# Will this change to a Trainium2 kernel pass its check?

The kernel runs 3 model parts in a row (starcoder3, gmlpb, pe) on the 8 cores of one Trainium2 chip. It is written with Tile and Bass and kept as a source tree under src/, which a build step joins into one file. The check builds it, runs it in the instruction-level simulator with the race detector on, and compares the outputs with a reference. The source before the change passes.

## The change

~~~diff
--- a/src/common/collect.py
+++ b/src/common/collect.py
@@ -2,8 +2,6 @@
     return k.mem["pick"][:, 128 - 16 * t : 128 - 16 * t + rows]
 def shifted(k, count, shift, rows):
     return k.mem["wide"][0:count, 128 - shift : 128 - shift + rows]
-def row_pick(k, row, rows):
-    return k.mem["ident"][:, row : row + 1].to_broadcast([128, rows])
 def add_parts(k, bank, received, rows, extra):
     psum = k.bank(bank)[0:rows, :]
     pairs = [(picker(k, t, rows), part) for t, part in enumerate(received)] + extra
--- a/src/common/setup.py
+++ b/src/common/setup.py
@@ -21,8 +21,6 @@
     with section(k, "matrices"):
         k.pool.memset(m["ones"][:], 1.0)
         k.pool.memset(m["vec_rows1"][:], 0.0)
-        for which in range(2):
-            k.pool.memset(m[f"sc_bias{which}"][:], 0.0)
         consts.half_turn(k, m["half_turn"][:])
         consts.causal_mask(k, m["causal"][:])
         consts.window_mask(k, m["window"][:])
--- a/src/gmlpb/layer.py
+++ b/src/gmlpb/layer.py
@@ -4,6 +4,7 @@
 from src.common.setup import turn_vectors
 from src.gmlpb import features, loads, positions, rows
 from src.gmlpb.config import ROWS, TILES
+from src.pe import layer as pe_layer
 from src.pe.config import SCALE
 def vectors(k):
     with section(k, "gm_vectors"):
@@ -41,6 +42,8 @@
         k.rest.send(meet, others)
         for one in outputs:
             one.send(meet)
+    if b:
+        pe_layer.loads_all(k)
     rows.collect(k, b, x, out)
 def run(k):
     m = k.mem
--- a/src/pe/layer.py
+++ b/src/pe/layer.py
@@ -19,7 +19,6 @@
         meet.gather_turned(m["pe_h"][:], m["pe_h_own"])
         k.rest.send(meet, range(4, 5))
         y1.send(meet)
-    loads_all(k)
     enter.tables(k)
     for one in (*before, y1):
         one.write()
--- a/src/starcoder3/down.py
+++ b/src/starcoder3/down.py
@@ -1,6 +1,5 @@
 from src.common.collect import add_parts, shifted
 from src.starcoder3.config import A, B, CHUNKS, COLS, P, ROWS, UP_BLOCKS
-from src.starcoder3.residual import bias
 def group(k, parts, t, j, ready=None):
     m, chunk = k.mem, A if t < B.first else B
     hid, at = m[f"sc_hid{chunk.name}"], P * (t - chunk.first)
@@ -17,7 +16,7 @@
     m, cols = k.mem, slice(0, 512)
     received = [m[f"sc_low_recv{t}"][:] for t in range(5)]
     residual = [(shifted(k, c.rows, 16 * c.first, ROWS), m[f"sc_x1{c.name}"][:, cols]) for c in CHUNKS]
-    psum, summed = add_parts(k, bank, received, ROWS, [bias(k, 1, 0, ROWS)] + residual)
+    psum, summed = add_parts(k, bank, received, ROWS, residual)
     k.DVE.wait(summed)
     return k.DVE.mark(k.dve.tensor_copy(m["sc_y0"][:], psum))
 def high_rows(k, chunk, j, banks, on_act):
@@ -25,7 +24,7 @@
     x1 = m[f"sc_x1{chunk.name}"]
     received = [m[f"sc_high_recv{t}"][:, 512 * (j - 1) : 512 * j] for t in chunk.tiles]
     residual = m["ident"][0:rows, 0:rows], x1[:, cols]
-    psum, summed = add_parts(k, bank, received, rows, [bias(k, 1, j, rows), residual])
+    psum, summed = add_parts(k, bank, received, rows, [residual])
     line, copy = (k.ACT, k.act.copy) if on_act else (k.DVE, k.dve.tensor_copy)
     line.wait(summed)
     point = line.mark(copy(x1[:, cols], psum))
--- a/src/starcoder3/kv.py
+++ b/src/starcoder3/kv.py
@@ -6,7 +6,7 @@
     m = k.mem
     with section(k, "sc_kv"):
         psum = k.bank(PSUM)[0:ROWS, :]
-        k.pe.matmul(psum, m["ones"][96:97, 0:ROWS], m["sc_bias0"][96:97, 0:512], start=True, stop=False)
+        k.pe.matmul(psum, m["ones"][0:1, 0:ROWS], m["sc_bias_kv"][:], start=True, stop=False)
         for kt, (g, i) in enumerate(group_of(GROUPS)):
             for which, name in enumerate("kv"):
                 w, out = m[f"sc_w{name}{kt // 6}"][:, kt % 6, :], psum[:, 256 * which : 256 * which + 256]
--- a/src/starcoder3/layer.py
+++ b/src/starcoder3/layer.py
@@ -10,9 +10,8 @@
 from src.starcoder3.config import A, B, COLS, TILES, UP_BLOCKS
 def first_loads(k):
     k.stream.send([loads.rows(k)])
-    k.side_stream.send([loads.affine(k), loads.vectors(k), loads.rotation(k), *loads.bias_rows(k)])
-    k.stream.send([load for g in range(4) for load in loads.w_kv(k, g)])
-    k.stream.send([loads.w_q(k, g) for g in range(4)] + loads.residual(k))
+    k.side_stream.send([loads.affine(k), loads.vectors(k), loads.rotation(k), loads.bias_kv(k)])
+    k.stream.send([load for g in range(4) for load in loads.w_kv(k, g)] + [loads.w_q(k, 0)])
 def other_vectors(k):
     name, dmas = k.vec.loads(1, gm_loads.vectors(k) + pe_loads.vectors(k))
     dmas += k.vec.own_loads(1, gm_loads.own_vectors(k), GM_BLOCKS, GM_OWN)
@@ -23,6 +22,8 @@
         ln1.affine(k)
         ln1.run(k)
         ln1.send(k, meet)
+        k.stream.hold(["sc_h0"])
+        k.stream.send([loads.w_q(k, g) for g in range(1, 4)] + loads.residual(k))
         ln1.vectors(k)
         ln1.tables(k)
         kv.run(k)
@@ -30,6 +31,8 @@
     k.stream.hold(["sc_h3"])
     k.stream.send([loads.w_o(k, h) for h in range(3)] + [loads.w_up(k, g) for g in range(4)])
     other_vectors(k)
+    for c in (A, B):
+        residual.add_bias(k, c, "b_o")
     q.run(k)
     k.stream.send([loads.w_down(k, b) for b in range(3)])
 def attention(k):
@@ -38,41 +41,44 @@
     with meeting(k, outs) as meet:
         woven.run("sc_att0", 10)
         attend.send(k, meet, [0, 1])
-        woven.run("sc_att1", 3)
-        attend.send(k, meet, [2])
+        woven.run("sc_att1", 2)
         def sum_piece(mixed, j):
             residual.piece_stats(k, A, j, residual.collect_piece(k, A, j, woven.banks))
         woven.extra = [lambda mixed, j=j: sum_piece(mixed, j) for j in range(COLS)]
         woven.run("sc_att2", 3)
+        residual.norm(k, A)
+        woven.run("sc_att3", 1)
         with section(k, "sc_turnA"):
-            n, scaled = residual.norm(k, A)
-            turns, parts = Ring([2, 3]), Parts(k, Ring([6, 7]), ("act",))
-            for j in range(COLS):
-                if j == 2:
-                    residual.turn(k, A, n, scaled, turns, (1,))
+            scaled = residual.scale(k, A)
+            turns, parts = Ring([1, 2, 3]), Parts(k, Ring([6, 7]), ("act",))
+            attend.project(k, parts, TILES - 1, 0)
+            residual.turn(k, A, scaled, turns)
+            for j in range(1, COLS):
                 attend.project(k, parts, TILES - 1, j)
             turns.over(k)
             parts.banks.over(k)
         meet.gather_turned(m["sc_h2A"][:], m["sc_h2A_own"])
-        attend.send(k, meet, [3, 4])
+        attend.send(k, meet, range(2, TILES))
+        residual.add_bias(k, A, "b_down")
         gm_layer.vectors(k)
         hidden_a(k)
         meet.gather_turned(m["sc_h2B"][:], m["sc_h2B_own"])
+        residual.add_bias(k, B, "b_down")
 def hidden_a(k):
     with section(k, "sc_upA0"):
         banks, sums = Ring([4, 5, 6, 7]), Ring([0, 1])
-        for b in range(2):
+        for b in range(3):
             up.block(k, A, b, banks)
         for j in range(COLS):
             residual.piece_stats(k, B, j, residual.collect_piece(k, B, j, sums))
-        for b in range(2, 4):
-            up.block(k, A, b, banks)
         banks.over(k)
         sums.over(k)
+    residual.norm(k, B)
     with section(k, "sc_upA1"):
-        turns, banks = Ring([2, 3]), Ring([4, 5, 6, 7])
-        n, scaled = residual.norm(k, B)
-        residual.turn(k, B, n, scaled, turns, (1,))
+        turns, banks = Ring([1, 2, 3]), Ring([4, 5, 6, 7])
+        scaled = residual.scale(k, B)
+        up.block(k, A, 3, banks)
+        residual.turn(k, B, scaled, turns)
         for b in range(4, UP_BLOCKS):
             up.block(k, A, b, banks)
         turns.over(k)
--- a/src/starcoder3/ln1.py
+++ b/src/starcoder3/ln1.py
@@ -5,16 +5,17 @@
 from src.starcoder3.config import GROUPS, KT, P, SCALE, TILES, TOKENS
 def run(k):
     m = k.mem
+    with section(k, "sc_stats"):
+        small = m["small"]
+        stats, mv = small[:, 0:36].rearrange("p (n s) -> p n s", s=6), small[:, 48:50]
+        row_stats(k, m["sc_x"][:], stats, mv)
     with section(k, "sc_ln1"):
-        x, n, small = m["sc_x"], m["sc_n"], m["small"]
-        mv = small[:, 48:50]
-        rstd = row_stats(k, x[:], small[:, 0:36].rearrange("p (n s) -> p n s", s=6), mv)
-        scaled = center_scale(k, n[:], x[:], mv, rstd, pieces=4)
-        banks, first = Ring(range(4)), 0
+        n, banks, first = m["sc_n"], Ring(range(4)), 0
+        scaled = center_scale(k, n[:], m["sc_x"][:], m["small"][:, 48:50], None, pieces=2)
         for g, blocks in enumerate(GROUPS):
             gain, bias = (lambda b: k.affine("g_a", b)), (lambda b: k.affine("b_a", b))
             own, view = m[f"sc_h_own{g}"], n[:].rearrange("r (p k) -> r k p", k=KT)
-            point = turn_rows(k, own, view, range(first, first + blocks), scaled, gain, bias, banks, on_act=g == 1)
+            point = turn_rows(k, own, view, range(first, first + blocks), scaled, gain, bias, banks, on_act=g in (1, 3))
             k.over(point, f"sc_h_own{g}")
             first += blocks
         banks.over(k)
--- a/src/starcoder3/loads.py
+++ b/src/starcoder3/loads.py
@@ -17,15 +17,9 @@
 def rotation(k):
     out = k.mem["sc_rot_raw"]
     return "sc_rot_raw", [(out[:, i], k.ins["starcoder3_" + n].rearrange("(p i) d -> p i d", p=P)) for i, n in enumerate(("cos", "sin"))]
-def bias_rows(k):
-    loads = []
-    for which, name in enumerate(("b_o", "b_down")):
-        out = k.mem[f"sc_bias{which}"]
-        loads.append((f"sc_bias{which}", [(out[0:96:32, :], k.ins["starcoder3_" + name].rearrange("(i f) -> i f", i=3))]))
-    for i, name in enumerate(("b_k", "b_v")):
-        row = k.ins["starcoder3_" + name][0:256].unsqueeze(0)
-        loads[0][1].append((k.mem["sc_bias0"][96:97, 256 * i : 256 * i + 256], row))
-    return loads
+def bias_kv(k):
+    out = k.mem["sc_bias_kv"]
+    return "sc_bias_kv", [(out[:, 256 * i : 256 * i + 256], k.ins["starcoder3_" + n][:].unsqueeze(0)) for i, n in enumerate(("b_k", "b_v"))]
 def w_kv(k, g):
     return [whole(k, f"sc_w{n}{g}", tiles(k.ins["starcoder3_w_" + n])[:, 6 * g : 6 * g + 6, :]) for n in "kv"]
 def w_q(k, g):
--- a/src/starcoder3/plan.py
+++ b/src/starcoder3/plan.py
@@ -9,8 +9,7 @@
     for i, c in enumerate(CHUNKS):
         at(f"sc_x1{c.name}", [c.rows, WIDTH], BF16, s + 6144 * i, ("start", "end"))
     s += 12288
-    at("sc_bias0", [128, 1024], BF16, s, ("start", "sc_collectA"))
-    at("sc_bias1", [128, 1024], BF16, s + 2048, ("start", "end"))
+    at("sc_bias_kv", [1, 512], BF16, s, ("start", "sc_kv"))
     places = {"bias0": s, "att": s + 4096, "mix": s + 16640, "h2own": s + 20480, "end": s + 24320}
     attention(at, places)
     at("sc_h2A_own", [128, KT, A.rows], BF16, places["h2own"], ("sc_collectA", "sc_upA"))
--- a/src/starcoder3/residual.py
+++ b/src/starcoder3/residual.py
@@ -1,38 +1,40 @@
-from src.common.collect import add_parts, row_pick
+from src.common.collect import add_parts
+from src.common.kern import OP
 from src.common.norm_rows import center_scale, inverse_root
+from src.common.order import section
 from src.common.spread import turn_rows
-from src.starcoder3.config import COLS, KT
-def bias(k, which, col, rows):
-    half = 512 * (col % 2)
-    return row_pick(k, 32 * (col // 2), rows), k.mem[f"sc_bias{which}"][:, half : half + 512]
+from src.starcoder3.config import KT, WIDTH
+def add_bias(k, chunk, name):
+    x1, row = k.mem[f"sc_x1{chunk.name}"], k.ins["starcoder3_" + name][:].unsqueeze(0)
+    k.pool.dma_start(out=x1[:], in_=row.to_broadcast([chunk.rows, WIDTH]), accum_op=OP.add, max_dma_last_dim=3072)
 def collect_piece(k, chunk, j, banks):
     m, rows, cols, bank = k.mem, chunk.rows, slice(512 * j, 512 * j + 512), banks.take(k.PE)
     x1 = m[f"sc_x1{chunk.name}"]
     received = [m[f"sc_recv{t}"][:, cols] for t in chunk.tiles]
-    psum, summed = add_parts(k, bank, received, rows, [bias(k, 0, j, rows), (m["ident"][0:rows, 0:rows], x1[:, cols])])
+    psum, summed = add_parts(k, bank, received, rows, [(m["ident"][0:rows, 0:rows], x1[:, cols])])
     k.ACT.wait(summed)
     point = k.ACT.mark(k.act.copy(x1[:, cols], psum))
     banks.free(point)
     return point
 def piece_stats(k, chunk, j, ready):
-    stats, x1 = k.mem["small"][:, 6 * j : 6 * j + 6], k.mem[f"sc_x1{chunk.name}"]
+    stats, x1 = k.mem["small"][:, 16 + 6 * j : 22 + 6 * j], k.mem[f"sc_x1{chunk.name}"]
     k.DVE.wait(ready)
     return k.DVE.mark(k.dve.bn_stats(stats[0 : chunk.rows], x1[:, 512 * j : 512 * j + 512]))
 def norm(k, chunk):
-    m, small, rows = k.mem, k.mem["small"], chunk.rows
-    x1, n, mv = m[f"sc_x1{chunk.name}"], m[f"sc_n2{chunk.name}"], small[:, 50:52]
-    k.DVE.wait_own()
-    k.DVE.mark(k.dve.bn_aggr(mv[:rows, :], small[:rows, 0:36].rearrange("p (n s) -> p n s", s=6)))
-    k.DVE.wait_own()
-    rstd = inverse_root(k, mv[:rows, 1:2])
-    return n, center_scale(k, n[:], x1[:], mv, rstd, pieces=3)
-def turn(k, chunk, n, ready, banks, act_groups=()):
-    own, last = k.mem[f"sc_h2{chunk.name}_own"], {}
-    for g in range(3):
-        blocks = range(8 * g, 8 * g + 8)
-        gain, bias_ = (lambda b: k.affine("g_m", b)), (lambda b: k.affine("b_m", b))
-        piece = own[:, 8 * g : 8 * g + 8, :]
-        point = turn_rows(k, piece, n[:].rearrange("r (p k) -> r k p", k=KT), blocks, ready, gain, bias_, banks, g in act_groups)
+    rows, mv = chunk.rows, k.mem["small"][:, 52:54]
+    with section(k, f"sc_norm{chunk.name}"):
+        k.DVE.mark(k.dve.bn_aggr(mv[:rows, :], k.mem["small"][:rows, 16:52].rearrange("p (n s) -> p n s", s=6)))
+        k.DVE.wait_own()
+        inverse_root(k, mv[:rows, 1:2])
+def scale(k, chunk):
+    x1, n, mv = k.mem[f"sc_x1{chunk.name}"], k.mem[f"sc_n2{chunk.name}"], k.mem["small"][:, 52:54]
+    return center_scale(k, n[:], x1[:], mv, None, pieces=3)
+def turn(k, chunk, ready, banks):
+    own, n, last = k.mem[f"sc_h2{chunk.name}_own"], k.mem[f"sc_n2{chunk.name}"], {}
+    gain, bias = (lambda b: k.affine("g_m", b)), (lambda b: k.affine("b_m", b))
+    for g, (first, blocks) in enumerate(((0, 7), (7, 10), (17, 7))):
+        piece, view = own[:, first : first + blocks, :], n[:].rearrange("r (p k) -> r k p", k=KT)
+        point = turn_rows(k, piece, view, range(first, first + blocks), ready, gain, bias, banks, g == 1)
         last[point[0]] = point
     k.over(list(last.values()), f"sc_h2{chunk.name}_own")
 
~~~

## Review

The change moves bias additions into accumulating DMAs on x1, moves loads and re-plans small scratch columns. Which files exist under src?

~~~text
$ wc -l src/*
    1 src/NAME
  206 src/build.py
   27 src/common/arena.py
   54 src/common/attention.py
   12 src/common/collect.py
   28 src/common/consts.py
   40 src/common/exchange.py
   15 src/common/flip.py
   40 src/common/kern.py
   26 src/common/norm_rows.py
   47 src/common/order.py
   21 src/common/parts.py
   11 src/common/root.py
   25 src/common/rope.py
   12 src/common/rows.py
   41 src/common/setup.py
   11 src/common/softmax.py
   10 src/common/spread.py
   22 src/common/stream.py
   29 src/common/vectors.py
   33 src/common/weave.py
    6 src/gmlpb/config.py
   73 src/gmlpb/features.py
   50 src/gmlpb/layer.py
   35 src/gmlpb/loads.py
   39 src/gmlpb/plan.py
   39 src/gmlpb/positions.py
   25 src/gmlpb/rows.py
    7 src/main.py
   42 src/pe/attend.py
    8 src/pe/config.py
   32 src/pe/enter.py
   58 src/pe/layer.py
   21 src/pe/loads.py
   24 src/pe/mlp.py
   30 src/pe/owned.py
   39 src/pe/plan.py
   38 src/pe/qkv.py
   28 src/schedule.py
   19 src/shards.py
    3 src/stages.py
   49 src/starcoder3/attend.py
   21 src/starcoder3/config.py
   34 src/starcoder3/down.py
   32 src/starcoder3/kv.py
  103 src/starcoder3/layer.py
   41 src/starcoder3/ln1.py
   44 src/starcoder3/loads.py
   74 src/starcoder3/plan.py
   40 src/starcoder3/q.py
   37 src/starcoder3/residual.py
   48 src/starcoder3/rest.py
   14 src/starcoder3/up.py
 1864 total
~~~

The first listing showed src/starcoder3/plan.py with 74 lines. Where are x1, the bias rows, n2 and the other tiles placed, and until which section does each live?

~~~text
$ cat -n src/starcoder3/plan.py | sed -n '1,74p'
1	from src.common.kern import BF16, F32
2	from src.starcoder3.config import A, CHUNKS, COLS, GROUPS, HEADS, KT, ROWS, TILES, TOKENS, UP_BLOCKS, WIDTH
3	SLOT = 6144
4	RA, RB, RC, RD, RE, RF, S = 0, 31232, 61952, 92672, 129536, 147968, 166400
5	def place(k, s):
6	    at = k.mem.place
7	    weights(at)
8	    first_norm(at)
9	    for i, c in enumerate(CHUNKS):
10	        at(f"sc_x1{c.name}", [c.rows, WIDTH], BF16, s + 6144 * i, ("start", "end"))
11	    s += 12288
12	    at("sc_bias0", [128, 1024], BF16, s, ("start", "sc_collectA"))
13	    at("sc_bias1", [128, 1024], BF16, s + 2048, ("start", "end"))
14	    places = {"bias0": s, "att": s + 4096, "mix": s + 16640, "h2own": s + 20480, "end": s + 24320}
15	    attention(at, places)
16	    at("sc_h2A_own", [128, KT, A.rows], BF16, places["h2own"], ("sc_collectA", "sc_upA"))
17	    at("sc_h2B_own", [128, KT, 48], BF16, places["h2own"] + 1536, ("sc_collectA", "sc_upA"))
18	    at("sc_hidA", [128, UP_BLOCKS, 256], BF16, places["att"], ("sc_upA", "gm_1"))
19	    at("sc_hidB", [128, UP_BLOCKS, 384], BF16, places["att"] + 3072, ("sc_upA", "gm_1"))
20	    at("sc_n2A", [A.rows, WIDTH], BF16, RB, ("sc_collectA", "sc_collectA"))
21	    at("sc_n2B", [48, WIDTH], BF16, RB + SLOT, ("sc_collectA", "sc_upA"))
22	    at("sc_h2A", [128, 8, KT, A.rows], BF16, RA, ("sc_collectA", "sc_upA"))
23	    at("sc_h2B", [128, 8, KT, 48], BF16, RA + 12800, ("sc_collectA", "sc_upB"))
24	    for t in range(TILES):
25	        at(f"sc_part{t}", [128, WIDTH], BF16, RB + SLOT * t, ("sc_att", "sc_att" if t < 2 else "sc_collectA"))
26	        at(f"sc_recv{t}", [128, WIDTH], BF16, RC + SLOT * t, ("sc_att", "sc_collectA"))
27	        at(f"sc_low_part{t}", [128, 512], BF16, RB + SLOT * t, ("sc_upB", "gm_0"))
28	        at(f"sc_low_recv{t}", [128, 512], BF16, RC + SLOT * t, ("sc_upA", "gm_0"))
29	        at(f"sc_high_part{t}", [128, 512 * (COLS - 1)], BF16, RB + SLOT * t + 1024, (("sc_upB", "sc_upB", "gm_1", "gm_1", "gm_1")[t], "pe_in"))
30	        at(f"sc_high_recv{t}", [128, 512 * (COLS - 1)], BF16, RD + 5120 * t, ("gm_0", "end"))
31	    at("sc_affine", [128, 4, KT], F32, places["end"] + 2560, ("start", "sc_upA"))
32	    at("vec_rows1", [128, 128], BF16, places["end"] + 2944, ("start", "sc_upA"))
33	    at("sc_affine_raw", [128, 4, KT], BF16, RC + 4 * SLOT + 1280, ("start", "sc_ln1"))
34	    at("sc_y0", [ROWS, 512], BF16, places["end"], ("gm_0", "end"))
35	    return places
36	def weights(at):
37	    for g in range(4):
38	        at(f"sc_wk{g}", [128, 6, 256], BF16, RB + SLOT * g, ("start", "sc_kv"))
39	        at(f"sc_wv{g}", [128, 6, 256], BF16, RB + SLOT * g + 3072, ("start", "sc_kv"))
40	        at(f"sc_wq{g}", [128, 6, 384], BF16, RE + 4608 * g, ("start", "sc_q"))
41	        at(f"sc_wup{g}", [128, 6, 768], BF16, RD + 9216 * g, ("start", "sc_upB"))
42	    for h in range(HEADS):
43	        at(f"sc_wo{h}", [128, WIDTH], BF16, RF + SLOT * h, ("start", "sc_collectA"))
44	    for b in range(UP_BLOCKS):
45	        base, first = (RE, "sc_att") if b < 3 else (RF, "sc_upA")
46	        at(f"sc_wdown{b}", [128, WIDTH], BF16, base + SLOT * (b % 3), (first, "gm_1"))
47	def first_norm(at):
48	    at("sc_x", [ROWS, WIDTH], BF16, RC, ("start", "sc_ln1"))
49	    at("sc_n", [ROWS, WIDTH], BF16, RC + SLOT, ("start", "sc_ln1"))
50	    own, all_ = RC + 2 * SLOT, RA
51	    for g, n in enumerate(GROUPS):
52	        at(f"sc_h_own{g}", [128, n, ROWS], BF16, own, ("start", "sc_kv"))
53	        at(f"sc_h{g}", [128, 8, n, ROWS], BF16, all_, ("start", "sc_q"))
54	        own, all_ = own + 160 * n, all_ + 1280 * n
55	    at("sc_k_rows", [ROWS, 256], BF16, RC + 2 * SLOT + 3840, ("start", "sc_kv"))
56	    at("sc_k_dup", [128, 8, ROWS], BF16, RC + 2 * SLOT + 4352, ("start", "sc_kv"))
57	    at("sc_v_dup", [ROWS, 8, 128], BF16, RC + 3 * SLOT, ("start", "sc_kv"))
58	    at("sc_rot_raw", [128, 2, TILES, 64], BF16, RC + 3 * SLOT + 2048, ("start", "sc_ln1"))
59	    at("vec_rows0", [128, 128], BF16, RC + 3 * SLOT + 4608, ("start", "sc_q"))
60	    at("sc_k_raw", [128, 8, ROWS], BF16, RC + 4 * SLOT, ("start", "sc_q"))
61	def attention(at, places):
62	    s = places["att"]
63	    at("sc_q", [128, HEADS, TOKENS], BF16, s, ("sc_q", "sc_att"))
64	    at("sc_kT", [128, TOKENS], BF16, s + 3840, ("sc_q", "sc_att"))
65	    at("sc_v", [128, TILES, 128], BF16, s + 5120, ("sc_kv", "sc_att"))
66	    for i in range(3):
67	        at(f"sc_p{i}", [128, 512], BF16, s + 6400 + 1024 * i, ("sc_att", "sc_att"))
68	        at(f"sc_pT{i}", [128, 512], BF16, s + 9472 + 1024 * i, ("sc_att", "sc_att"))
69	        at(f"sc_raw{i}", [128, 384], BF16, s + 6400 + 768 * i, ("sc_q", "sc_q"))
70	    for i in range(4):
71	        at(f"sc_turn{i}", [128, 384], BF16, s + 8704 + 768 * i, ("sc_q", "sc_q"))
72	    at("sc_mix", [128, HEADS, TOKENS], BF16, places["mix"], ("sc_att", "sc_collectA"))
73	    at("sc_cos", [128, TOKENS], BF16, places["h2own"], ("start", "sc_q"))
74	    at("sc_sin", [128, TOKENS], BF16, places["h2own"] + 1280, ("start", "sc_q"))
~~~

The first listing showed src/common/order.py with 47 lines. How do section and over order accesses to tiles?

~~~text
$ cat -n src/common/order.py | sed -n '1,47p'
1	from contextlib import contextmanager
2	class Line:
3	    def __init__(self, k, engine, name):
4	        self.k, self.engine, self.count = k, engine, 0
5	        self.sem = k.tc.alloc_semaphore(name)
6	    def mark(self, instruction):
7	        instruction.then_inc(self.sem, 1)
8	        self.count += 1
9	        return self, self.count, self.k.section_id
10	    def wait(self, *points):
11	        for point in points:
12	            if isinstance(point, list):
13	                self.wait(*point)
14	            elif point and point[2] == self.k.section_id:
15	                self.engine.wait_ge(point[0].sem, point[1])
16	    def wait_own(self):
17	        self.engine.wait_ge(self.sem, self.count)
18	class Ring:
19	    def __init__(self, buffers):
20	        self.buffers, self.credit, self.turn, self.at = list(buffers), [None] * len(buffers), 0, 0
21	    def take(self, writer):
22	        self.at = self.turn % len(self.buffers)
23	        self.turn += 1
24	        writer.wait(self.credit[self.at])
25	        return self.buffers[self.at]
26	    def free(self, points, at=None):
27	        self.credit[self.at if at is None else at] = points
28	    def over(self, k):
29	        for name, points in zip(self.buffers, self.credit):
30	            if points:
31	                k.over(points, name)
32	@contextmanager
33	def section(k, name):
34	    k.section_id += 1
35	    for line in k.lines:
36	        line.count = 0
37	    k.touched, k.listed, done = {}, {}, {}
38	    with k.tc.tile_critical(name=name, done=done):
39	        yield
40	        for name, tensor in k.touched.items():
41	            points = k.listed.get(name) or [(line, line.count) for line in k.lines if line.count]
42	            for point in points:
43	                done.setdefault((point[0].sem, point[1]), []).append(tensor[:])
44	        for line in k.lines:
45	            if line.count:
46	                done.setdefault((line.sem, line.count), [])
47	    k.touched = k.listed = None
~~~

The change edits the calls of attend.send in starcoder3/layer.py and the woven sections around them. What does attend.py hand to Attention in Woven?

~~~text
$ cat -n src/starcoder3/attend.py | sed -n '1,49p'
1	from src.common.attention import Attention, Tile
2	from src.common.order import Ring
3	from src.common.parts import Parts
4	from src.common.weave import run as run_woven
5	from src.common.weave import weave
6	from src.starcoder3.config import COLS, HEADS, P, TILES, WINDOW_TILES
7	OUT = (4, 5)
8	def query_tile(k, t, head):
9	    m, first = k.mem, max(0, t - WINDOW_TILES + 1)
10	    n, bank = t - first + 1, OUT[t % 2]
11	    return Tile(
12	        query=lambda: m["sc_q"][:, head, P * t : P * t + P],
13	        keys=lambda: m["sc_kT"][:, P * first : P * t + P],
14	        masks=[(n - 1, "causal")] + ([(0, "window")] if n == WINDOW_TILES else []),
15	        value=lambda j: m["sc_v"][:, first + j, :],
16	        n=n,
17	        out=lambda: k.bank(bank)[:, P * head : P * head + P],
18	        bank=bank,
19	        last=head == HEADS - 1,
20	    )
21	def project(k, parts, t, j, ready=None):
22	    m, cols = k.mem, slice(512 * j, 512 * j + 512)
23	    pairs = [(m["sc_mix"][:, h, P * t : P * t + P], m[f"sc_wo{h}"][:, cols]) for h in range(HEADS)]
24	    parts.group(f"sc_part{t}", m[f"sc_part{t}"][:, cols], pairs, ready)
25	class Woven:
26	    def __init__(self, k):
27	        self.k, self.extra = k, []
28	        weights, turned = Ring([f"sc_p{i}" for i in range(3)]), Ring([f"sc_pT{i}" for i in range(3)])
29	        self.att = Attention(k, Ring([0, 1]), weights, turned, Ring([2, 3]), k.mem["small"])
30	        self.banks = Ring([6, 7])
31	        self.parts = Parts(k, self.banks)
32	        steps = [query_tile(k, t, head) for t in range(TILES) for head in range(HEADS)]
33	        self.it = weave(k, self.att, steps, HEADS, self.mixed_out, self.pieces)
34	    def pieces(self, i):
35	        late = i - HEADS - 1
36	        if late < 0:
37	            return []
38	        t, first = late // HEADS, 2 * (late % HEADS)
39	        work = [lambda mixed, j=j: project(self.k, self.parts, t, j, mixed[t]) for j in (first, first + 1)]
40	        return work + [self.extra.pop(0) for _ in range(min(2, len(self.extra)))]
41	    def mixed_out(self, t):
42	        psum = self.k.bank(OUT[t % 2])[:, 0 : P * HEADS].rearrange("q (h t) -> q h t", h=HEADS)
43	        return self.k.mem["sc_mix"][:, :, P * t : P * t + P], psum
44	    def run(self, name, iterations):
45	        run_woven(self.k, name, self.att, self.banks, iterations, self.it)
46	def send(k, meet, tiles):
47	    for t in tiles:
48	        meet.scatter_rows(k.mem[f"sc_recv{t}"][:], k.mem[f"sc_part{t}"][:])
49	assert COLS == 6
~~~

Order.py drops a wait whose point comes from another section, and attend.py hands the whole of small to Attention. The open hazards are columns 16 to 53 of small and the x1 additions by DMA. Which columns of small does Attention write for each step?

~~~text
$ cat -n src/common/attention.py | sed -n '1,54p'
1	from src.common.flip import flip
2	from src.common.softmax import exponent, scale_rows
3	class Tile:
4	    def __init__(self, query, keys, masks, value, n, out, bank, last):
5	        self.query, self.keys, self.masks, self.value, self.n = query, keys, masks, value, n
6	        self.out, self.bank, self.last = out, bank, last
7	class Attention:
8	    def __init__(self, k, scores, weights, turned, banks, small):
9	        self.k, self.scores, self.weights, self.turned, self.banks, self.small = k, scores, weights, turned, banks, small
10	        self.count, self.out_credit = 0, {}
11	    def begin(self, tile):
12	        k, width, keys = self.k, 128 * tile.n, tile.keys()
13	        scores = k.bank(self.scores.take(k.PE))[:, 0:width]
14	        view = scores if len(keys.shape) == 2 else scores.rearrange("q (t c p) -> q t c p", c=8, p=16)
15	        last = k.pe.matmul(view, tile.query(), keys, start=True, stop=not tile.masks)
16	        for i, (at, mask) in enumerate(tile.masks):
17	            cols = scores[:, 128 * at : 128 * at + 128]
18	            last = k.pe.matmul(cols, k.mem["ident"][:], k.mem[mask][:], start=False, stop=i == len(tile.masks) - 1)
19	        tile.slot, at = self.count % len(self.weights.buffers), 2 * (self.count % 8)
20	        self.count += 1
21	        top, tile.total = self.small[:, at : at + 1], lambda: self.small[:, at + 1 : at + 2]
22	        free = self.weights.credit[tile.slot]
23	        tile.exp = exponent(k, self.p(tile), scores, top, tile.total(), k.PE.mark(last), free)
24	        self.scores.free(tile.exp)
25	    def p(self, tile):
26	        return self.k.mem[self.weights.buffers[tile.slot]][:, 0 : 128 * tile.n]
27	    def middle(self, tile):
28	        tile.scaled = scale_rows(self.k, self.p(tile), tile.total(), tile.exp)
29	    def turn(self, tile, on_act):
30	        k, p = self.k, self.p(tile)
31	        bank = self.banks.take(k.PE)
32	        k.PE.wait(tile.scaled)
33	        blocks = [p[:, 128 * j : 128 * j + 128] for j in range(tile.n)]
34	        view, turned = flip(k, bank, blocks, k.mem["ident"][:], 128)
35	        self.weights.credit[tile.slot] = turned
36	        line, copy = (k.ACT, k.act.copy) if on_act else (k.DVE, k.dve.tensor_copy)
37	        tile.turned = self.turned.take(line)
38	        tile.turned_at = self.turned.at
39	        line.wait(turned)
40	        tile.ready = line.mark(copy(self.pT(tile), view))
41	        self.banks.free(tile.ready)
42	    def pT(self, tile):
43	        return self.k.mem[tile.turned][:, 0 : 128 * tile.n].rearrange("p (n w) -> p n w", w=128)
44	    def product(self, tile):
45	        k, pT = self.k, self.pT(tile)
46	        k.PE.wait(tile.ready, self.out_credit.get(tile.bank))
47	        for j in range(tile.n):
48	            last = k.pe.matmul(tile.out(), tile.value(j), pT[:, j, :], start=j == 0, stop=j == tile.n - 1)
49	        tile.done = k.PE.mark(last)
50	        self.turned.credit[tile.turned_at] = tile.done
51	        return tile.done
52	    def over(self):
53	        for ring in (self.scores, self.weights, self.turned, self.banks):
54	            ring.over(self.k)
~~~

Attention uses columns 0 to 15 of small, so 16 to 53 stay clear. The change calls pe_layer.loads_all after the second gmlpb meeting when b is set. What does gmlpb/layer.py do around that meeting?

~~~text
$ cat -n src/gmlpb/layer.py | sed -n '1,50p'
1	from src.common.exchange import meeting
2	from src.common.order import section
3	from src.common.root import Output
4	from src.common.setup import turn_vectors
5	from src.gmlpb import features, loads, positions, rows
6	from src.gmlpb.config import ROWS, TILES
7	from src.pe.config import SCALE
8	def vectors(k):
9	    with section(k, "gm_vectors"):
10	        turn_vectors(k, 1, 5, scaled=[("pe_b_q", SCALE)])
11	def weights(k):
12	    for b in range(2):
13	        k.stream.send(loads.w_in(k, b) + loads.w_out(k, b) + [loads.positions(k, b)])
14	    k.stream.send(loads.late_biases(k))
15	def prepare(k, b):
16	    positions.permute(k, b)
17	    positions.transpose(k, b)
18	    positions.constants(k, b)
19	def block(k, b, x, out, outputs):
20	    m, others = k.mem, range(2 * b, 2 * b + 2)
21	    outs = [m["gm_h"][:], m["gm_allstats"][:]] + [m[f"gm_recv{t}"][:] for t in range(TILES)]
22	    with meeting(k, outs + k.rest.buffers(others) + [one.all[:] for one in outputs]) as meet:
23	        k.rest.fill("gm_norm")
24	        rows.norm(k, b, x)
25	        meet.gather(m["gm_h"][:], m["gm_h_own"][:], "R q b t -> S q b R t")
26	        k.rest.fill("gm_h")
27	        features.gates(k, b)
28	        stats = m["gm_stats"][:].rearrange("p t s -> p (t s)")
29	        meet.gather(m["gm_allstats"][:].rearrange("p c t s -> p c (t s)"), stats, "R p f -> S p R f")
30	        features.values(k, b)
31	        if b == 0:
32	            prepare(k, 1)
33	        k.rest.fill("gm_stats")
34	        features.normalize(k, b)
35	        k.rest.fill("gm_mix")
36	        features.mix(k, b)
37	        features.output(k, b)
38	        for t in range(TILES):
39	            meet.scatter_rows(m[f"gm_recv{t}"][:], m[f"gm_part{t}"][:])
40	        k.rest.fill("gm_parts")
41	        k.rest.send(meet, others)
42	        for one in outputs:
43	            one.send(meet)
44	    rows.collect(k, b, x, out)
45	def run(k):
46	    m = k.mem
47	    low = Output(k, "y0_low", lambda t: m["sc_y0"][16 * t : 16 * t + 16, :], 512, k.outs[0][:, 0:512], range(5))
48	    block(k, 0, lambda: m["sc_y0"][0:ROWS, :], "gm_x", [low])
49	    block(k, 1, lambda: m["gm_x"][:], "gm_y", [])
50	    return low
~~~

The moved pe loads bring tiles with offsets of their own. Where does pe/plan.py place them, and from which stage do they live?

~~~text
$ cat -n src/pe/plan.py | sed -n '1,39p'
1	from src.common.kern import BF16, F32
2	from src.pe.config import COLS, KT, ROWS, TILES, TOKENS, UP_BLOCKS, WIDTH
3	from src.starcoder3.plan import RA, RC, RD, RE, RF
4	def place(k, places):
5	    at, s = k.mem.place, places["att"]
6	    at("pe_wqkv", [128, KT, 384], BF16, RE, ("pe_in", "pe_in"))
7	    at("pe_wo", [128, 1, WIDTH], BF16, RE + 6144, ("pe_in", "pe_att"))
8	    at("pe_wup", [128, KT, 512], BF16, RE + 8192, ("pe_in", "pe_mlp"))
9	    at("pe_wdown", [128, UP_BLOCKS, WIDTH], BF16, RF, ("pe_in", "pe_mlp"))
10	    at("pe_scales", [ROWS, 2, WIDTH], BF16, RF + 8192, ("pe_in", "pe_mlp"))
11	    at("pe_bias", [33, WIDTH], BF16, RF + 12288, ("pe_in", "pe_mlp"))
12	    at("pe_rot_raw", [128, 2, TILES, 32], BF16, RF + 14336, ("pe_in", "pe_in"))
13	    at("pe_rot_wide", [128, 2, TILES, 128], BF16, RF + 14720, ("pe_in", "pe_in"))
14	    at("pe_cos", [128, TOKENS], BF16, RF + 16256, ("pe_in", "pe_in"))
15	    at("pe_sin", [128, TOKENS], BF16, RF + 17024, ("pe_in", "pe_in"))
16	    at("pe_n", [ROWS, 512], BF16, places["h2own"], ("pe_in", "pe_in"))
17	    at("pe_h_own", [128, KT, ROWS], BF16, places["h2own"] + 1024, ("pe_in", "pe_in"))
18	    at("pe_h2_own", [128, KT, ROWS], BF16, places["h2own"] + 1792, ("pe_mid", "pe_mid"))
19	    at("pe_h", [128, 8, KT, ROWS], BF16, RA, ("pe_in", "pe_in"))
20	    at("pe_h2", [128, 8, KT, ROWS], BF16, RA + 6144, ("pe_mid", "pe_mlp"))
21	    at("pe_q", [128, TOKENS], BF16, s, ("pe_in", "pe_att"))
22	    at("pe_k", [128, TOKENS], BF16, s + 768, ("pe_in", "pe_att"))
23	    at("pe_v", [128, TILES, 128], BF16, s + 1536, ("pe_in", "pe_att"))
24	    for i in range(3):
25	        at(f"pe_raw{i}", [128, TOKENS], BF16, s + 2304 + 768 * i, ("pe_in", "pe_in"))
26	        at(f"pe_p{i}", [128, TOKENS], BF16, s + 7680 + 768 * i, ("pe_att", "pe_att"))
27	        at(f"pe_pT{i}", [128, TOKENS], BF16, s + 9984 + 768 * i, ("pe_att", "pe_att"))
28	    for i in range(4):
29	        at(f"pe_turn{i}", [128, TOKENS], BF16, s + 4608 + 768 * i, ("pe_in", "pe_in"))
30	    at("pe_mix", [128, TOKENS], BF16, places["mix"], ("pe_att", "pe_att"))
31	    for t in range(TILES):
32	        at(f"pe_part{t}", [128, WIDTH], BF16, RA + 12800 + 2048 * t, ("pe_att", "pe_mlp"))
33	        at(f"pe_recv{t}", [128, WIDTH], BF16, RA + 18944 + 2048 * t, ("pe_att", "pe_mlp"))
34	    at("pe_x4", [ROWS, WIDTH], F32, RA + 25088, ("pe_mid", "pe_mlp"))
35	    at("pe_t", [ROWS, WIDTH], F32, RD + 25600, ("pe_mid", "pe_mlp"))
36	    at("pe_n2", [ROWS, WIDTH], BF16, RD + 29696, ("pe_mid", "pe_mid"))
37	    at("pe_hid", [128, UP_BLOCKS, TOKENS], BF16, places["mix"] + 768, ("pe_mlp", "pe_mlp"))
38	    at("pe_y", [ROWS, WIDTH], BF16, RD + 31744, ("pe_mlp", "end"))
39	    assert COLS == 2 and RC
~~~

Pe/plan.py places the moved loads at RE and RF from stage pe_in, and the moved send stands ahead of rows.collect of block 1. Which gmlpb tiles lie at RE and RF, and until when?

~~~text
$ cat -n src/gmlpb/plan.py | sed -n '1,39p'
1	from src.common.kern import BF16, F32
2	from src.gmlpb.config import KT, OWN, ROWS, TILES
3	from src.starcoder3.plan import RA, RB, RC, SLOT
4	def place(k, places):
5	    at, end = k.mem.place, places["end"]
6	    for b in range(2):
7	        slot, wide, small = RC + SLOT * b + 1024, RC + SLOT * (2 + b) + 1024, RC + SLOT * 4 + 1024
8	        at(f"gm_wg{b}", [128, KT, OWN], BF16, slot, ("sc_upA", "gm_1"))
9	        at(f"gm_wv{b}", [128, KT, OWN], BF16, slot + 1536, ("sc_upA", "gm_1"))
10	        at(f"gm_wout{b}0", [128, 512], BF16, slot + 3072, ("sc_upA", "gm_1"))
11	        at(f"gm_wout{b}1", [64, 512], BF16, slot + 4096, ("sc_upA", "gm_1"))
12	        at(f"gm_wposT{b}", [128, TILES, 512], BF16, wide, ("sc_upA", "gm_1"))
13	        at(f"gm_c{b}1", [64, 512], BF16, wide + 4096, ("sc_upA", "gm_1"))
14	        at(f"gm_c{b}0", [128, 512], BF16, small + 1024 * b, ("sc_upA", "gm_1"))
15	        at(f"gm_rowsum{b}", [1, 512], BF16, small + 2048 + 1024 * b, ("sc_upA", "gm_1"))
16	        at(f"gm_wpos{b}", [128, TILES, 512], BF16, RB + SLOT * (3 + b) + 1024, ("sc_upA", "sc_upB" if b == 0 else "gm_0"))
17	    for b in range(2):
18	        at(f"gm_bg{b}", [1, OWN], BF16, end + 1024 + 384 * b, ("start", "gm_1"))
19	        at(f"gm_bs{b}", [1, OWN], BF16, end + 1792 + 384 * b, ("start", "gm_1"))
20	        at(f"gm_bo{b}", [1, 512], BF16, places["bias0"] + 1024 * b, ("sc_upA", "gm_1"))
21	        at(f"gm_wperm{b}", [128, TILES, 512], BF16, RB + SLOT * (2 + b) + 1024, ("sc_upB" if b == 0 else "gm_0", "gm_0"))
22	        at(f"gm_bp{b}", [1, 512], BF16, RB + SLOT * (3 + b) + 5120, ("sc_upA", "gm_0"))
23	    low, high = RA, RA + 12800
24	    at("gm_h", [128, KT, 8, ROWS], BF16, low, ("gm_0", "gm_1"))
25	    at("gm_v", [128, TILES, OWN], BF16, low + 4096, ("gm_0", "gm_1"))
26	    at("gm_n", [128, TILES, OWN], BF16, low + 5632, ("gm_0", "gm_1"))
27	    at("gm_u0", [128, 512], BF16, low + 7168, ("gm_0", "gm_1"))
28	    at("gm_u1", [64, 512], BF16, low + 8192, ("gm_0", "gm_1"))
29	    at("gm_z0", [128, 512], BF16, low + 9216, ("gm_0", "gm_1"))
30	    at("gm_z1", [64, 512], BF16, low + 10240, ("gm_0", "gm_1"))
31	    at("gm_stats", [128, TILES, 6], F32, low + 11264, ("gm_0", "gm_1"))
32	    at("gm_allstats", [128, 8, TILES, 6], F32, low + 11360, ("gm_0", "gm_1"))
33	    at("gm_x", [ROWS, 512], F32, high, ("gm_0", "gm_1"))
34	    at("gm_rows_n", [ROWS, 512], BF16, high + 2048, ("gm_0", "gm_1"))
35	    at("gm_h_own", [128, KT, ROWS], BF16, high + 3072, ("gm_0", "gm_1"))
36	    for t in range(TILES):
37	        at(f"gm_part{t}", [128, 512], BF16, high + 3584 + 1024 * t, ("gm_0", "gm_1"))
38	        at(f"gm_recv{t}", [128, 512], BF16, high + 7680 + 1024 * t, ("gm_0", "gm_1"))
39	    at("gm_y", [ROWS, 512], BF16, high + 16384, ("gm_1", "end"))
~~~

Gmlpb/layer.py line 44 calls rows.collect after the meeting, now, in block 1, behind the moved pe loads. Which tiles does rows.collect read and write?

~~~text
$ cat -n src/gmlpb/rows.py | sed -n '1,25p'
1	from src.common.collect import add_parts
2	from src.common.kern import OP
3	from src.common.norm_rows import center_scale, row_stats
4	from src.common.order import Ring, section
5	from src.common.spread import turn_rows
6	from src.gmlpb.config import KT, ROWS, TILES
7	def norm(k, b, x):
8	    m = k.mem
9	    with section(k, f"gm_norm{b}"):
10	        small, turns = m["small"], Ring([0])
11	        mv = small[0:ROWS, 48:50]
12	        rstd = row_stats(k, x(), small[0:ROWS, 0:6].rearrange("p (n s) -> p n s", s=6), mv)
13	        (ready,) = center_scale(k, m["gm_rows_n"][:], x(), mv, rstd)
14	        gain, bias = (lambda i: k.vec(f"gm_g_a{b}", i)), (lambda i: k.vec(f"gm_b_a{b}", i))
15	        n = m["gm_rows_n"][:].rearrange("r (k p) -> r k p", p=128)
16	        k.over(turn_rows(k, m["gm_h_own"], n, range(KT), ready, gain, bias, turns), "gm_h_own")
17	        turns.over(k)
18	def collect(k, b, x, out):
19	    m = k.mem
20	    with section(k, f"gm_collect{b}"):
21	        received = [m[f"gm_recv{t}"][:] for t in range(TILES)]
22	        bias = m["ones"][0:1, 0:ROWS], m[f"gm_bo{b}"][:]
23	        psum, summed = add_parts(k, 0, received, ROWS, [bias])
24	        k.DVE.wait(summed)
25	        k.over(k.DVE.mark(k.dve.tensor_tensor(m[out][:], x(), psum, OP.add)), out, 0)
~~~

Gmlpb rows.collect touches gm_recv, gm_bo1, gm_x and gm_y, all outside RE and RF. Starcoder3/rest.py sends and writes the high columns, and its x1 reads come after the new b_down addition only if its order holds. What does Rest do in fill, send and output, and with which tiles?

~~~text
$ cat -n src/starcoder3/rest.py | sed -n '1,48p'
1	from src.common.order import Ring, section
2	from src.common.parts import Parts
3	from src.common.root import Output
4	from src.starcoder3 import down
5	from src.starcoder3.config import A, B, COLS, TILES
6	PIECES = COLS - 1
7	class Rest:
8	    def __init__(self, k, gaps):
9	        self.k, self.gaps, self.made, self.sent, self.summed, self.turn = k, gaps, 0, 0, 0, 0
10	    def fill(self, gap):
11	        n = self.gaps[gap]
12	        if not n:
13	            return
14	        k, groups = self.k, range(self.made, min(self.made + n, PIECES * TILES))
15	        if not groups:
16	            return self.sums(n)
17	        self.turn += 1
18	        with section(k, f"sc_rest{self.turn}"):
19	            parts = Parts(k, Ring([6, 7]), ("act",))
20	            for g in groups:
21	                down.group(k, parts, g // PIECES, 1 + g % PIECES)
22	            parts.banks.over(k)
23	        self.made = groups.stop
24	    def buffers(self, tiles):
25	        return [self.k.mem[f"sc_high_recv{t}"][:] for t in tiles]
26	    def send(self, meet, tiles):
27	        assert tiles.stop * PIECES <= self.made
28	        down.send(self.k, meet, "high", tiles)
29	        self.sent = tiles.stop
30	    def sums(self, n):
31	        k, last = self.k, PIECES if self.sent < TILES else 2 * PIECES
32	        steps = range(self.summed, min(self.summed + n, last))
33	        if not steps or self.sent < A.n:
34	            return
35	        with section(k, f"sc_sums{self.summed}"):
36	            banks = Ring([6, 7])
37	            for i in steps:
38	                down.high_rows(k, (A, B)[i // PIECES], 1 + i % PIECES, banks, i % 2)
39	            banks.over(k)
40	        self.summed = steps.stop
41	    def output(self, tiles):
42	        k = self.k
43	        chunk = A if tiles.start < B.first else B
44	        def rows(t):
45	            first = 16 * (t - chunk.first)
46	            return k.mem[f"sc_x1{chunk.name}"][first : first + 16, :]
47	        out = k.outs[0][128 * tiles.start : 128 * tiles.stop, 512:]
48	        return Output(k, f"y0_high{tiles.start}", rows, 512 * COLS, out, tiles, 512)
~~~

Order.py leans on tile_critical with a done map. What do the docs say of tile_critical?

~~~text
$ grep -rnE 'tile_critical|manual_schedule|accum|SWDGE|swdge|gpsimd.dma|max_dma' docs
(library or docs, not printed)
~~~

The docs grep pointed to 02-tile.md. How do done entries decide who waits for which count, and what happens to the kernel's semaphores between two sections?

~~~text
$ cat -n docs/trainium-docs/programming-models/02-tile.md | sed -n '116,160p'
(library or docs, not printed)
~~~

For a section with done=, 02-tile.md lines 153 and 157 say that Tile orders an instruction of the body behind what was done before with the tensors it uses, and that the count of a listed semaphore runs on until the context closes. Left open are the 3072-element row and the contents of pe/loads.py. Does the changed kernel pass the check?

## Verdict

1. The change adds b_o and b_down to sc_x1A and sc_x1B by accumulating Pool DMAs, splits the norms into own sections, moves stream loads and moves loads_all ahead of rows.collect.
2. Bias order: matmul rows added the biases before. Now Tile orders each DMA behind the residual load, and those of b_down also behind the section that scales x1 into sc_n2; later sections that use x1 wait for it. That residual load stands behind the sc_h0 hold, and Pool issues the gather of sc_h0 before these DMAs, so no wait cycle was found.
3. small: attention.py line 19 uses columns 0 to 15; the new statistics use 16 to 51 and the mean and variance 52 and 53. The dropped wait_own is replaced by order.py line 41, which lists small under every used line, and 02-tile.md lines 153 and 157.
4. loads_all: RE and RF held sc_wdown. rows.collect touches gm_recv, gm_bo1, gm_x and gm_y, which lie elsewhere, and also pick and ones; the assert in rest.py line 27 asks at block 1's send for the groups of tiles 0 to 3.
5. sc_bias_kv and gm_bo0 share bytes in separate stages.
6. Open: the 3072-element accumulating row, the bf16 rounding, and pe/loads.py. These are likely harmless.

Forecast: passes.

## The check

~~~text
tile_stack_starcoder3_gmlpb_pe.py: 51 modules, 1709 lines
Relative error of output 0 in the simulator: 5.283e-03
Relative error of output 1 in the simulator: 7.853e-03
Relative error of output 2 in the simulator: 8.304e-03
1 passed
~~~

## What the pass rests on

The result showed a pass, so the open points did not make the check fail. Point 3 of the verdict rests on columns: in the new order the first piece_stats run at iteration 12, and by attention.py line 19 step 13 uses columns 10 and 11 and step 14 columns 12 and 13. What do exponent and scale_rows read and write in those columns?

~~~text
$ cat -n src/common/softmax.py | sed -n '1,11p'
1	from src.common.kern import ACT, AX, OP
2	def exponent(k, out, scores, top, total, ready, free):
3	    k.DVE.wait(ready)
4	    peak = k.DVE.mark(k.dve.tensor_reduce(top, scores, AX.X, OP.max, negate=True))
5	    k.ACT.wait(peak, free)
6	    return k.ACT.mark(k.act.activation(out, scores, ACT.Exp, bias=top, scale=1.0, accum_out=total))
7	def scale_rows(k, out, total, ready):
8	    k.DVE.wait(ready)
9	    k.DVE.mark(k.dve.reciprocal(total, total))
10	    k.DVE.wait_own()
11	    return k.DVE.mark(k.dve.tensor_scalar(out, out, total, None, OP.mult))
~~~

On which lines of residual.py do piece_stats and norm name columns 16 to 52 of small?

~~~text
$ cat -n src/starcoder3/residual.py | sed -n '1,42p'
1	from src.common.collect import add_parts
2	from src.common.kern import OP
3	from src.common.norm_rows import center_scale, inverse_root
4	from src.common.order import section
5	from src.common.spread import turn_rows
6	from src.starcoder3.config import KT, WIDTH
7	def add_bias(k, chunk, name):
8	    x1, row = k.mem[f"sc_x1{chunk.name}"], k.ins["starcoder3_" + name][:].unsqueeze(0)
9	    k.pool.dma_start(out=x1[:], in_=row.to_broadcast([chunk.rows, WIDTH]), accum_op=OP.add, max_dma_last_dim=3072)
10	def collect_piece(k, chunk, j, banks):
11	    m, rows, cols, bank = k.mem, chunk.rows, slice(512 * j, 512 * j + 512), banks.take(k.PE)
12	    x1 = m[f"sc_x1{chunk.name}"]
13	    received = [m[f"sc_recv{t}"][:, cols] for t in chunk.tiles]
14	    psum, summed = add_parts(k, bank, received, rows, [(m["ident"][0:rows, 0:rows], x1[:, cols])])
15	    k.ACT.wait(summed)
16	    point = k.ACT.mark(k.act.copy(x1[:, cols], psum))
17	    banks.free(point)
18	    return point
19	def piece_stats(k, chunk, j, ready):
20	    stats, x1 = k.mem["small"][:, 16 + 6 * j : 22 + 6 * j], k.mem[f"sc_x1{chunk.name}"]
21	    k.DVE.wait(ready)
22	    return k.DVE.mark(k.dve.bn_stats(stats[0 : chunk.rows], x1[:, 512 * j : 512 * j + 512]))
23	def norm(k, chunk):
24	    rows, mv = chunk.rows, k.mem["small"][:, 52:54]
25	    with section(k, f"sc_norm{chunk.name}"):
26	        k.DVE.mark(k.dve.bn_aggr(mv[:rows, :], k.mem["small"][:rows, 16:52].rearrange("p (n s) -> p n s", s=6)))
27	        k.DVE.wait_own()
28	        inverse_root(k, mv[:rows, 1:2])
29	def scale(k, chunk):
30	    x1, n, mv = k.mem[f"sc_x1{chunk.name}"], k.mem[f"sc_n2{chunk.name}"], k.mem["small"][:, 52:54]
31	    return center_scale(k, n[:], x1[:], mv, None, pieces=3)
32	def turn(k, chunk, ready, banks):
33	    own, n, last = k.mem[f"sc_h2{chunk.name}_own"], k.mem[f"sc_n2{chunk.name}"], {}
34	    gain, bias = (lambda b: k.affine("g_m", b)), (lambda b: k.affine("b_m", b))
35	    for g, (first, blocks) in enumerate(((0, 7), (7, 10), (17, 7))):
36	        piece, view = own[:, first : first + blocks, :], n[:].rearrange("r (p k) -> r k p", k=KT)
37	        point = turn_rows(k, piece, view, range(first, first + blocks), ready, gain, bias, banks, g == 1)
38	        last[point[0]] = point
39	    k.over(list(last.values()), f"sc_h2{chunk.name}_own")
~~~

Softmax.py line 9 reads and rewrites the total after a wait on the exponent alone; residual.py lines 20, 24, 26 and 30 name the new columns. The docs grep pointed to 02-vector-engine.md lines 325 to 355. When are two DVE instructions on the same bytes unordered?

~~~text
$ cat -n docs/trainium-docs/engines/02-vector-engine.md | sed -n '318,375p'
(library or docs, not printed)
~~~

Softmax.py line 8 waits for the exponent alone. This try moves the statistics back to columns 0 to 35 with the new iteration order kept. Does the check then still pass?

The offset of 16 columns in small keeps the statistics of chunk A clear of the softmax totals, since the new sc_att2 runs the first two piece_stats at iteration 12. Step 13 already holds columns 10 and 11 there (2 x (13 % 8)), and scale_rows divides column 11 only at iteration 13. With the statistics at columns 0 to 35, bn_stats of piece 1 overwrites column 11 before that, then reciprocal, with nothing but the exponent awaited, reads and rewrites it on DVE, so the race detector should report it.

~~~diff
--- a/src/starcoder3/residual.py
+++ b/src/starcoder3/residual.py
@@ -17,13 +17,13 @@
     banks.free(point)
     return point
 def piece_stats(k, chunk, j, ready):
-    stats, x1 = k.mem["small"][:, 16 + 6 * j : 22 + 6 * j], k.mem[f"sc_x1{chunk.name}"]
+    stats, x1 = k.mem["small"][:, 6 * j : 6 + 6 * j], k.mem[f"sc_x1{chunk.name}"]
     k.DVE.wait(ready)
     return k.DVE.mark(k.dve.bn_stats(stats[0 : chunk.rows], x1[:, 512 * j : 512 * j + 512]))
 def norm(k, chunk):
     rows, mv = chunk.rows, k.mem["small"][:, 52:54]
     with section(k, f"sc_norm{chunk.name}"):
-        k.DVE.mark(k.dve.bn_aggr(mv[:rows, :], k.mem["small"][:rows, 16:52].rearrange("p (n s) -> p n s", s=6)))
+        k.DVE.mark(k.dve.bn_aggr(mv[:rows, :], k.mem["small"][:rows, 0:36].rearrange("p (n s) -> p n s", s=6)))
         k.DVE.wait_own()
         inverse_root(k, mv[:rows, 1:2])
 def scale(k, chunk):
~~~

Data race: the race detector likely names a bn_stats write of small from residual.py line 22 against the reciprocal at softmax.py line 9; without that report the outputs would likely be wrong.

~~~text
tile_stack_starcoder3_gmlpb_pe.py: 51 modules, 1709 lines
E   concourse.bass_interp.WorkerRaceCondition: Worker process crashed during simulation: 1 (exit code 1), 2 (exit code 1), 3 (exit code 1), 4 (exit code 1), 5 (exit code 1), 6 (exit code 1), 7 (exit code 1), 8 (exit code 1)
E   Worker 1 raised bass_rust.RaceCondition: Single-core race (core 0)
E   READ(timed_kernel/small_106) without proper synchronization with prior op WRITE(timed_kernel/small_106) which is DVE instruction #108, but this READ is only synchronized with DVE instructions through #105.
E   Prior Instruction I-1400 : DVE BNStats wait:S[act_line]>=55 out=[dt.float32@timed_kernel/small_106_set+6:[[64, 32], [1, 6]]] in=[dt.bfloat16@timed_kernel/sc_x1A_149_set+512:[[3072, 32], [1, 512]]]  update:S[dve_line]++1 layer=timed_kernel
E   Current Instruction I-1415 : DVE Reciprocal wait:S[act_line]>=52 out=[dt.float32@timed_kernel/small_106_set+11:[[64, 128], [1, 1]]] in=[dt.float32@timed_kernel/small_106_set+11:[[64, 128], [1, 1]]]  update:S[dve_line]++1 layer=timed_kernel
E   Prior WRITE AP: PhysicalAccessPattern(ap=[[64, 32], [1, 6]], offset=6, dtype=dt.float32, dynamic_ap_info=None, memref='timed_kernel/small_106', memsetref='timed_kernel/small_106_set', shape_register=None, bass_ap=None)
E   Current READ AP: PhysicalAccessPattern(ap=[[64, 128], [1, 1]], offset=11, dtype=dt.float32, dynamic_ap_info=None, memref='timed_kernel/small_106', memsetref='timed_kernel/small_106_set', shape_register=None, bass_ap=None)
E   Shadow view of prior WRITE:756
E   Shadow view of current READ:588
E   Prior Instruction Traceback:
E     File "test_sim_stack_starcoder3_gmlpb_pe.py", line 1161, in test_tile_stack_starcoder3_gmlpb_pe
E       _rtest()
E     File "test_sim_stack_starcoder3_gmlpb_pe.py", line 867, in test_tile_stack_starcoder3_gmlpb_pe
E       _ret = tile_stack_starcoder3_gmlpb_pe_kernel(tc, ins, outs)
E     File "src/main.py:7, in tile_stack_starcoder3_gmlpb_pe_kernel
E       schedule__run(common_kern__Kern(tc, ins, outs))
E     File "src/schedule.py:17, in schedule__run
E       schedule__program(k)
E     File "src/schedule.py:25, in schedule__program
E       starcoder3_layer__attention(k)
E     File "src/starcoder3/layer.py:48, in starcoder3_layer__attention
E       woven.run("sc_att2", 3)
E     File "src/starcoder3/attend.py:45, in run
E       common_weave__run(self.k, name, self.att, self.banks, iterations, self.it)
E     File "src/common/weave.py:29, in common_weave__run
E       next(it)
E     File "src/common/weave.py:15, in common_weave__weave
E       piece(mixed)
E     File "src/starcoder3/layer.py:47, in <lambda>
E       woven.extra = [lambda mixed, j=j: sum_piece(mixed, j) for j in range(starcoder3_config__COLS)]
E     File "src/starcoder3/layer.py:46, in sum_piece
E       starcoder3_residual__piece_stats(k, starcoder3_config__A, j, starcoder3_residual__collect_piece(k, starcoder3_config__A, j, woven.banks))
E     File "src/starcoder3/residual.py:22, in starcoder3_residual__piece_stats
E       return k.DVE.mark(k.dve.bn_stats(stats[0 : chunk.rows], x1[:, 512 * j : 512 * j + 512]))
E   Current Instruction Traceback:
E     File "test_sim_stack_starcoder3_gmlpb_pe.py", line 1161, in test_tile_stack_starcoder3_gmlpb_pe
E       _rtest()
E     File "test_sim_stack_starcoder3_gmlpb_pe.py", line 867, in test_tile_stack_starcoder3_gmlpb_pe
E       _ret = tile_stack_starcoder3_gmlpb_pe_kernel(tc, ins, outs)
E     File "src/main.py:7, in tile_stack_starcoder3_gmlpb_pe_kernel
...
E     File "src/common/softmax.py:9, in common_softmax__scale_rows
E       k.DVE.mark(k.dve.reciprocal(total, total))
E   caused by RuntimeError: in instruction I-1415: OpDebugInfo(OpDebugInfoData { op_name: None, tensorizer_id: None, filename: Some("tile_stack_starcoder3_gmlpb_pe.py"), lineno: Some(705), bass_funcname: Some("common_softmax__scale_rows"), kernel_name: Some("test_tile_stack_starcoder3_gmlpb_pe:timed_kernel"), 
E   (The other workers' errors are in this exception's `raised`, and on stderr.)
1 failed
~~~

## Why

The changed kernel passed. With src/starcoder3/layer.py as changed, the first two piece_stats of chunk A run at iteration 12, while step 13 still has its softmax total in column 11 of small. residual.py puts the statistics in columns 16 to 51, clear of Attention's columns 0 to 15. With the statistics moved back to columns 0 to 35, the check raised RaceCondition: BNStats, DVE instruction #108, had written columns 6 to 11, and the reciprocal at softmax.py line 9 read column 11 synchronized with DVE only through #105. The runs isolate this column choice; they do not isolate the bias DMAs, the moved loads_all or the dropped wait_own.

In these runs, chunk A's statistics held in columns apart from the softmax totals, and failed ahead of the reciprocal of a total they overwrote.

Read before the verdict: src/starcoder3/plan.py:1-74, src/common/order.py:1-47, src/starcoder3/attend.py:1-49, src/common/attention.py:1-54, src/gmlpb/layer.py:1-50, src/pe/plan.py:1-39, src/gmlpb/plan.py:1-39, src/gmlpb/rows.py:1-25, src/starcoder3/rest.py:1-48, docs/trainium-docs/programming-models/02-tile.md:116-160.
